# Will this change to a Trainium2 kernel pass its check?

The kernel runs 3 model parts in a row (siglip, confl, internlm) on the 8 cores of one Trainium2 chip. It is written with Tile and Bass and kept as a source tree under src/, which a build step joins into one file. The check builds it, runs it in the instruction-level simulator with the race detector on, and compares the outputs with a reference. The source before the change passes.

## The change

~~~diff
--- a/src/common/sems.py
+++ b/src/common/sems.py
@@ -3,7 +3,7 @@
 vec_in1 vec_in2 vec_in3 qk_pe qk_dve qk_act v_pe
 v_act v_dve res_pe h1_act h1_dve vec_in cst_dve vec_pe vec_dve rot_pe rot_dve
 rot_act tab_pe tab_dve norm_in glu_pe glu_act glu_dve cv_pe cv_dve cv_tr
-cv_act window nb_pe nb_dve ns_dve sent sent0 il_rms il_new il_pt norm_in2 y2_pe y2_act kt_pe kt_act il_pe il_dve il_act il_sq fold_dve il_fold
+cv_act window val_in nb_pe nb_dve ns_dve sent sent0 il_rms il_new il_pt norm_in2 y2_pe y2_act kt_pe kt_act il_pe il_dve il_act il_sq fold_dve il_fold
 fold_pe fold_w fold_k hand_pe y_dve""".split()
 HALVES = ["own_pe", "own_dve", "own_act", "res_in"]
 REMOTE = ["gat0", "gat1", "sct00", "sct01", "sct10", "sct11", "conv", "yout0", "yout1", "yout2", "last", "free", "hello", "rms"]
--- a/src/common/warm.py
+++ b/src/common/warm.py
@@ -2,9 +2,6 @@
     zeros = a["sel"][:, 0, 16:17].broadcast_to([128, 512])
     for _ in range(n):
         nc.tensor.matmul(a.f32(bank), a["ident"][:, :], zeros, start=True, stop=True, skip_group_check=True)
-def shift(nc, a, n, bank):
-    for _ in range(n):
-        nc.tensor.matmul(a.f32(bank, 1), a["ident"][:, :], a["sel"][:, 0, 16:17], start=True, stop=True, skip_group_check=True)
 def table(nc, a, func, i):
     nc.scalar.activation(a["junk"][0:1, i : i + 1], a["ident32"][0:1, 0:1], func)
 
--- a/src/internlm/mix.py
+++ b/src/internlm/mix.py
@@ -29,8 +29,8 @@
         for b in range(half * n, half * n + n, 2):
             part, c = divmod(b, plan.VB)
             if b % plan.KB == 0:
-                for which in (0, 100):
-                    t.wait_ge(*stream.at(plan.VAL[b // plan.KB] + which))
+                for ready in plan.loaded(s, stream, b // plan.KB):
+                    t.wait_ge(*ready)
             for i in range(2):
                 last = b % n == n - 2 and i == 1
                 x = t.matmul(out[:, b % n : b % n + 2, :], a[f"v{part}"][:, c // 2, i, :], weights[:, b // 2, i, :, :], start=False, stop=last, skip_group_check=True)
--- a/src/internlm/plan.py
+++ b/src/internlm/plan.py
@@ -1,5 +1,6 @@
 KEY = range(40, 48)
 VAL = range(50, 58)
+POOL = 4
 W = range(60, 66)
 WO = 66
 KB, KQ, VB = 16, 8, 32
@@ -14,11 +15,19 @@
         stream.load(eng, KEY[c], a["kTc"][:, KB * c : KB * c + KB, :].rearrange("p b e -> p (b e)"), src[c, :, :])
 def values(eng, a, stream, ins, chunks):
     for c in chunks:
-        src = ins["internlm_v_past"][KB * c : KB * c + KB].rearrange("(n z) k (p x) e -> z p (n k) (x e)", z=2, x=2)
-        part, lo = divmod(KB * c, VB)
-        for z in range(2):
-            out = a[f"v{part}"][64 * z : 64 * z + 64, lo // 2 : lo // 2 + KB // 2, :, :].rearrange("p n x e -> p n (x e)")
-            stream.load(eng, VAL[c] + 100 * (1 - z), out, src[z])
+        for z, (out, src) in enumerate(pairs(a, ins, c)):
+            stream.load(eng, VAL[c] + 100 * (1 - z), out, src)
+def pairs(a, ins, c):
+    src = ins["internlm_v_past"][KB * c : KB * c + KB].rearrange("(n z) k (p x) e -> z p (n k) (x e)", z=2, x=2)
+    part, lo = divmod(KB * c, VB)
+    for z in range(2):
+        yield a[f"v{part}"][64 * z : 64 * z + 64, lo // 2 : lo // 2 + KB // 2, :, :].rearrange("p n x e -> p n (x e)"), src[z]
+def values_pool(nc, a, s, ins):
+    for c in range(POOL, 8):
+        for out, src in pairs(a, ins, c):
+            nc.gpsimd.dma_start(out=out, in_=src).then_inc(s.val_in, 16)
+def loaded(s, stream, c):
+    return [(s.val_in, 32 * (c - POOL + 1))] if c >= POOL else [stream.at(VAL[c] + i) for i in (0, 100)]
 def weights(eng, a, stream, ins):
     for i, n in enumerate("qkv"):
         for t in range(2):
--- a/src/prologue.py
+++ b/src/prologue.py
@@ -67,10 +67,6 @@
     iplan.last(nc.sync, a, stream, ins)
     wait(s.gat[0], 6)
     values(3, 4)
-    wait(s.sct[1][1], 6)
-    keys(7, 8)
-    wait(s.gat[1], 7)
-    values(4, 8)
 def columns(nc, a, s, vs, vt, vc):
     ps = a.f32(7, vs.w)
     nc.tensor.wait_ge(s.col_act, 1)
--- a/src/schedule.py
+++ b/src/schedule.py
@@ -10,6 +10,7 @@
 from src.confl import plan as cplan
 from src.confl import qkv as cqkv
 from src.internlm import keys, mix, scores, spread
+from src.internlm import plan as iplan
 from src.internlm import qkv as iqkv
 from src.siglip import attn as sattn
 from src.siglip import chain as schain
@@ -17,7 +18,7 @@
 from src.siglip import start
 ACT = mybir.ActivationFunctionType
 BF = mybir.dt.bfloat16
-def blocks(nc, a, s, stream, vs, vc, full):
+def blocks(nc, a, s, stream, ins, vs, vc, full):
     S, C = (lambda n: a["vecS"][:, vs.col[n] :]), (lambda n: a["vecC"][:, vc.col[n] :])
     C1 = lambda n: C(n)[:, 0:1]
     key = lambda c: keys.chunk(nc, a, s, stream, c, (4, 7))
@@ -127,6 +128,10 @@
     down2(0, 1, {})
     own.seed(nc, a, s, 1, 5, 256)
     up2(1, 0, {2: lambda: got(1, 5, 0.5, True)})
+    nc.scalar.wait_ge(s.sct[1][1], ARRIVE * 6)
+    iplan.keys(nc.scalar, a, stream, ins, (7,))
+    outputs.arrived(nc.scalar, s.yout0, 2)
+    nc.scalar.nop().then_inc(s.fin, 1)
     def last_norm():
         own.average(nc, a, s, 1, 5)
         chain.final(nc, a, s, 1, 5)
@@ -144,6 +149,7 @@
     for send in rest:
         send()
     mix.scatter(nc, a, s)
+    iplan.values_pool(nc, a, s, ins)
     warm(nc, a, 9, 0)
 def tail(nc, a, s, full):
     outputs.send(nc, s, s.yout1, (full[2], a["y1_1"][:, :], 0))
@@ -170,7 +176,7 @@
         start.run(nc, a, s, stream, a["vecS"][:, vs.col["b_q"] :], lambda: prologue.first_columns(nc, a, s, vs), lambda: prologue.columns(nc, a, s, vs, vt, vc),
                   lambda: prologue.small(nc, a, s, stream, ins))
         prologue.bulk(nc, a, s, stream, ins, pid)
-        blocks(nc, a, s, stream, vs, vc, full)
+        blocks(nc, a, s, stream, ins, vs, vc, full)
         tail(nc, a, s, full)
         own.rows(nc, a, s, 0, own.place(a, 0, 5, 256))
         mix.values(nc, a, s, stream)
@@ -182,8 +188,6 @@
         outputs.arrived(nc.scalar, s.yout2, 1)
         nc.scalar.nop().then_inc(s.fin3, 1)
         mix.project(nc, a, s, stream, 7)
-        outputs.arrived(nc.sync, s.yout0, 2)
-        nc.sync.nop().then_inc(s.fin, 1)
         exchange.sent(nc, s)
         nc.gpsimd.wait_ge(s.sent0, outputs.ENGINES.bit_count() * 5)
         nc.gpsimd.wait_ge(s.hello, 16)
--- a/src/siglip/attn.py
+++ b/src/siglip/attn.py
@@ -1,5 +1,4 @@
 from src.common import attention, gains, mlp
-from src.common.warm import shift
 from src.siglip import chain, ff, plan, qkv
 from src.siglip.config import D, DH
 def run(nc, a, s, stream):
@@ -7,7 +6,6 @@
     k = lambda hd: a["kT"][:, hd, :]
     v = lambda c, hd: a["V"][:, c, hd * DH : hd * DH + DH]
     mix = lambda hd, h: a["mixT"][0:DH, hd, h * 256 : h * 256 + 256]
-    shift(nc, a, 45, 2)
     for sem in (s.qk_dve, s.qk_act):
         nc.tensor.wait_ge(sem, 2)
     def fill():
~~~

## Review

The change moves value chunks 4 to 7 onto a gpsimd queue with semaphore val_in, moves key chunk 7 and the yout0 arrival to the scalar engine, and removes the shift matmuls. What does src/schedule.py issue on each engine, and in what order, around the changed places?

~~~text
$ cat -n src/schedule.py | sed -n '88,167p'
88	    key(2)
89	    keep(0, 3)
90	    got(1, 3, 1.0, True)
91	    go(1, 3)
92	    out(1, 3)
93	    keep(1, 3)
94	    for b in range(4):
95	        mlp.free(nc, s, b)
96	    warm(nc, a, 5, 2)
97	    conv.glu(nc, a, s, stream, 0, 5, C1)
98	    warm(nc, a, 4, 2)
99	    conv.glu(nc, a, s, stream, 1, 5, C1)
100	    table(nc, a, ACT.Silu, 4)
101	    nc.tensor.wait_ge(s.kt_act, 6)
102	    conv.taps(nc, a, s)
103	    iqkv.angles(nc, a)
104	    for c in (3, 4):
105	        keys.chunk(nc, a, s, stream, c, (2, 3))
106	    for h in range(2):
107	        own.seed(nc, a, s, h, 4, 256)
108	    nc.tensor.wait_ge(s.kt_act, 10)
109	    conv.norm(nc, a, s, C1)
110	    for j, h in enumerate((1, 0)):
111	        conv.project(nc, a, s, stream, h, (40 + 4 * j, 32 + 2 * j, 8 + 2 * j), {})
112	    ff.fold(nc, a, s, stream, "f2", gains.F2, 2, cplan.F2UP, C("b_f2up")[:, 0:4])()
113	    nc.tensor.wait_ge(s.cv_dve, 4)
114	    for h in (1, 0):
115	        got(h, 4, 1.0, True)
116	        go(h, 4)
117	        out(h, 4)
118	        for c in (5, 6) if h else ():
119	            key(c)
120	        keep(h, 4)
121	    warm(nc, a, 7, 2)
122	    up2 = lambda j, h, hooks: ff.up(nc, a, s, stream, h, "f2", 18 + 4 * j, 6, C("b_f2up"), cplan.F2UP, hooks)
123	    down2 = lambda j, h, hooks, later=None: ff.down(nc, a, s, stream, h, "f2", 18 + 4 * j, (48 + 4 * j, 36 + 4 * j, 12), cplan.F2DOWN, hooks, later)
124	    for t in range(2):
125	        iqkv.fold(nc, a, s, stream, C(f"ilm_g{t}"), t)
126	    up2(0, 1, {})
127	    down2(0, 1, {})
128	    own.seed(nc, a, s, 1, 5, 256)
129	    up2(1, 0, {2: lambda: got(1, 5, 0.5, True)})
130	    def last_norm():
131	        own.average(nc, a, s, 1, 5)
132	        chain.final(nc, a, s, 1, 5)
133	        spread.turn(nc, a, s)
134	    def last_factor():
135	        spread.average(nc, a, s)
136	        spread.factor(nc, a, s)
137	    rest = []
138	    last_norm()
139	    down2(1, 0, {2: last_factor}, rest)
140	    spread.launch(nc, a, s)
141	    key(7)
142	    mix.residual(nc, a, s)
143	    nc.gpsimd.wait_ge(s.gat[1], ARRIVE * 7)
144	    for send in rest:
145	        send()
146	    mix.scatter(nc, a, s)
147	    warm(nc, a, 9, 0)
148	def tail(nc, a, s, full):
149	    outputs.send(nc, s, s.yout1, (full[2], a["y1_1"][:, :], 0))
150	    table(nc, a, ACT.Exp, 5)
151	    iqkv.project(nc, a, s, 7)
152	    iqkv.rotate(nc, a, s)
153	    scores.cached(nc, a, s, lambda: (own.seed(nc, a, s, 0, 5, 256), own.total(nc, a, s, 0, 5, 256)))
154	    scores.softmax(nc, a, s, lambda: own.add(nc, a, s, 0, 5, 256, 0.5))
155	    outputs.arrived(nc.scalar, s.yout1, 1)
156	    nc.scalar.nop().then_inc(s.fin1, 1)
157	def run(tc, ins, outs):
158	    nc = tc.nc
159	    ins = {n: t[(slice(None),) * len(t.shape)] for n, t in ins.items()}
160	    a = Arena(nc, plan.SLAB)
161	    for table in plan.tables():
162	        a.place(table)
163	    s, stream = Sems(tc), Stream(tc)
164	    vs, vc, vt = vectors.Vectors(), vectors.Vectors(), vectors.Vectors()
165	    rows = (outs[0], outs[1][0:256, :], outs[1][256:512, :])
166	    full = [nc.dram_tensor(f"full{i}", list(o.shape), BF) for i, o in enumerate(rows)]
167	    done = {(s.fin, 1): [full[0][:, :]], (s.fin1, 1): [full[2][:, :]], (s.fin3, 1): [full[1][:, :]], (s.fin2, 1): a.listed(None, range(8))}
~~~

The result shows Arena with hand-placed tables, key(7) after spread.launch, and a gpsimd wait on gat[1] at line 143 before the sends and mix.scatter. Which waits and orders does src/prologue.py hold on the sync engine, including the gat[1] and sct[1][1] waits that the change deletes?

~~~text
$ cat -n src/prologue.py | sed -n '1,75p'
1	from src.common import consts, exchange, gains, vectors
2	from src.common.exchange import ARRIVE
3	from src.confl import plan as cplan
4	from src.internlm import plan as iplan
5	from src.siglip import entry, qkv
6	from src.siglip import plan as splan
7	def first(nc, a, s, stream, ins, vs, vc, vt):
8	    pid = nc.scalar.partition_id()
9	    entry.load(nc, a, s, ins, pid)
10	    splan.vectors(vs, ins)
11	    vectors.load(nc.sync, vs, a["rowS"], s.vec_in, slice(splan.FIRST))
12	    splan.load(nc, a, stream, ins)
13	    consts.make(nc, a, s)
14	    exchange.prepare(nc, s)
15	    cplan.vectors(vc, vt, ins)
16	    iplan.vectors(vc, vt, ins)
17	    cplan.vectors_pid(vc, ins, pid)
18	    vectors.load(nc.sync, vs, a["rowS"], s.vec_in1, slice(splan.FIRST, None))
19	    vectors.load(nc.sync, vt, a["rowT"], s.vec_in3)
20	    vectors.load(nc.sync, vc, a["rowC"], s.vec_in2, slice(-cplan.PIDS))
21	    vectors.load(nc.scalar, vc, a["rowC"], s.vec_in2, slice(-cplan.PIDS, None))
22	    here = nc.sync.partition_id()
23	    nc.tensor.wait_ge(s.con_dve, 1)
24	    return here
25	def first_columns(nc, a, s, vs):
26	    ps = a.f32(7, vs.w)
27	    vectors.columns(nc, a, vs, a["rowS"], ps, (s.vec_in, 16 * splan.FIRST), s.vec_pe, slice(0, 18))
28	    nc.scalar.wait_ge(s.vec_pe, 1)
29	    nc.scalar.copy(a["biasA"][:, :], ps[:, 0:9])
30	    nc.scalar.copy(a["gainA"][:, :], ps[:, 9:18]).then_inc(s.col_act, 1)
31	def small(nc, a, s, stream, ins):
32	    for eng in (nc.scalar, nc.gpsimd):
33	        eng.wait_ge(s.gat[1], ARRIVE)
34	    gains.load(nc.gpsimd, a, s, ins)
35	    splan.load_rows(nc, a, stream, ins)
36	    cplan.load_rows(nc, a, stream, ins)
37	def bulk(nc, a, s, stream, ins, pid):
38	    wait = lambda sem, n: nc.sync.wait_ge(sem, ARRIVE * n)
39	    keys = lambda *r: iplan.keys(nc.sync, a, stream, ins, range(*r))
40	    values = lambda *r: iplan.values(nc.sync, a, stream, ins, range(*r))
41	    wait(s.gat[1], 1)
42	    splan.load_rest(nc, a, s, stream, ins)
43	    cplan.load_first(nc, a, stream, ins)
44	    cplan.load(nc, a, stream, ins, cplan.WO)
45	    cplan.load(nc, a, stream, ins, cplan.PW2)
46	    nc.sync.wait_ge(s.vec_pe, 4)
47	    nc.sync.wait_ge(s.window, 1)
48	    keys(0, 3)
49	    wait(s.sct[0][1], 2)
50	    cplan.load(nc, a, stream, ins, cplan.WQ)
51	    keys(3, 4)
52	    wait(s.sct[1][1], 2)
53	    keys(4, 5)
54	    wait(s.sct[0][1], 3)
55	    keys(5, 7)
56	    wait(s.gat[1], 4)
57	    cplan.load_gated(nc, a, s, ins, pid)
58	    iplan.weights(nc.sync, a, stream, ins)
59	    values(0, 2)
60	    cplan.load_norm(nc, a, s, ins)
61	    wait(s.gat[1], 5)
62	    cplan.load_last(nc.sync, a, stream, ins, cplan.F2UP)
63	    values(2, 3)
64	    wait(s.conv, 1)
65	    cplan.load_last(nc.sync, a, stream, ins, cplan.F2DOWN)
66	    wait(s.sct[1][1], 5)
67	    iplan.last(nc.sync, a, stream, ins)
68	    wait(s.gat[0], 6)
69	    values(3, 4)
70	    wait(s.sct[1][1], 6)
71	    keys(7, 8)
72	    wait(s.gat[1], 7)
73	    values(4, 8)
74	def columns(nc, a, s, vs, vt, vc):
75	    ps = a.f32(7, vs.w)
~~~

Lines 70 to 73 show the old order on sync: sct[1][1] at 6 before key chunk 7, gat[1] at 7 before value chunks 4 to 7. Where are the tile kTc, the value tiles and Stream placed or defined, and where are sct[1] and yout0 used?

~~~text
$ grep -rnE 'kTc|"v0"|"v1"|f"v\{|class Stream|class Arena|class Sems|yout0|plan\.KEY|def arrived|def shift|shift\(|qk_act|qk_dve|s\.sct\[1|def scatter' src
src/prologue.py:52:    wait(s.sct[1][1], 2)
src/prologue.py:66:    wait(s.sct[1][1], 5)
src/prologue.py:70:    wait(s.sct[1][1], 6)
src/schedule.py:66:    nc.gpsimd.wait_ge(s.sct[1][1], ARRIVE * 3)
src/schedule.py:83:    outputs.send(nc, s, s.yout0, *((full[0], a[f"y0_{h}"][:, :], h) for h in range(2)))
src/schedule.py:185:        outputs.arrived(nc.sync, s.yout0, 2)
src/internlm/mix.py:17:def scatter(nc, a, s):
src/internlm/mix.py:36:                x = t.matmul(out[:, b % n : b % n + 2, :], a[f"v{part}"][:, c // 2, i, :], weights[:, b // 2, i, :, :], start=False, stop=last, skip_group_check=True)
src/internlm/plan.py:14:        stream.load(eng, KEY[c], a["kTc"][:, KB * c : KB * c + KB, :].rearrange("p b e -> p (b e)"), src[c, :, :])
src/internlm/plan.py:20:            out = a[f"v{part}"][64 * z : 64 * z + 64, lo // 2 : lo // 2 + KB // 2, :, :].rearrange("p n x e -> p n (x e)")
src/internlm/scores.py:21:        x = t.matmul(out[:, b, :], a["kTc"][:, b, :], a["qI"][:, b, :], start=b == 0, stop=b == B - 1, skip_group_check=True)
src/internlm/keys.py:5:    t, out = nc.tensor, a["kTc"][:, plan.KB * c : plan.KB * c + plan.KB, :]
src/internlm/keys.py:7:    t.wait_ge(*stream.at(plan.KEY[c]))
src/common/warm.py:5:def shift(nc, a, n, bank):
src/common/outputs.py:15:def arrived(eng, sem, sends):
src/common/arena.py:6:class Arena:
src/common/stream.py:2:class Stream:
src/common/mlp.py:54:def scatter(nc, a, s, h, u, D, copies):
src/common/plan.py:48:    yield chain(94464, 102656, ("v0", BF, 128, 16, 2, 128))
src/common/plan.py:49:    yield chain(102656, 110848, ("v1", BF, 128, 16, 2, 128))
src/common/plan.py:55:    yield chain(175584, SLAB, ("kTc", BF, 128, 128, 128))
src/common/exchange.py:5:def scatter(nc, s, out, src, sem):
src/common/sems.py:3:vec_in1 vec_in2 vec_in3 qk_pe qk_dve qk_act v_pe
src/common/sems.py:9:REMOTE = ["gat0", "gat1", "sct00", "sct01", "sct10", "sct11", "conv", "yout0", "yout1", "yout2", "last", "free", "hello", "rms"]
src/common/sems.py:10:class Sems:
src/siglip/attn.py:10:    shift(nc, a, 45, 2)
src/siglip/attn.py:11:    for sem in (s.qk_dve, s.qk_act):
src/siglip/attn.py:17:        nc.tensor.wait_ge(s.qk_dve, 4)
src/siglip/qkv.py:47:            t.wait_ge(s.qk_dve, hd + 1)
src/siglip/qkv.py:59:        nc.vector.tensor_scalar(a["qT"][0:DH, hd, cols], ps, b, SCALE, ALU.add, ALU.mult).then_inc(s.qk_dve, 1)
src/siglip/qkv.py:66:        nc.scalar.activation(a["kT"][0:DH, hd, :], ps, ACT.Identity, bias=b).then_inc(s.qk_act, 1)
~~~

Placement is in src/common/plan.py: v0 at 94464 to 102656, v1 to 110848, kTc from 175584. Chunk size 16 and VB 32 mean chunks 4 to 7 fill v2 and v3. Which earlier tiles share the bytes of v2, v3 and the last sixteen batches of kTc?

~~~text
$ cat -n src/common/plan.py | sed -n '1,80p'
1	from concourse import mybir
2	BF, F = mybir.dt.bfloat16, mybir.dt.float32
3	SLAB = 208896
4	def chain(o, end, *items):
5	    out = {}
6	    for name, dtype, *shape in items:
7	        n = 4 if dtype == F else 2
8	        for s in shape[1:]:
9	            n *= s
10	        out[name] = (o, shape, dtype)
11	        o += -(-n // 32) * 32
12	    assert o <= end, (items[0][0], o, end)
13	    return out
14	def constants():
15	    yield chain(0, 2176, ("ident", BF, 128, 128), ("sel", BF, 128, 2, 32), ("gsum", F, 128, 128), ("selg", BF, 4, 128),
16	                ("perm", BF, 128, 128), ("fold", F, 128, 32), ("ident32", F, 128, 128), ("junk", F, 128, 8), ("ones", F, 128, 1), ("parity", F, 128, 2))
17	    yield chain(208352, 208896, ("ones1", F, 1, 128), ("eps", F, 1, 2, 2))
18	    yield chain(2176, 11072, ("biasA", BF, 128, 9), ("gainA", F, 128, 9), ("vecS", F, 128, 64),
19	                ("vecC", F, 128, 64), ("taps", F, 128, 17), ("brow", BF, 4, 8, 288), ("qkvb", F, 128, 6))
20	def owner():
21	    both = lambda name, dtype, n: ((name + "0", dtype, 128, n), (name + "1", dtype, 128, n))
22	    yield chain(11072, 22528, ("xown", F, 128, 2, 288), *both("xn", BF, 288), *both("tmp", F, 288),
23	                *both("hsend", BF, 288), ("st", F, 128, 2, 6), ("mv", F, 128, 2, 2), ("tot", F, 128, 2, 4), ("nw", F, 128, 2, 8),
24	                *both("y0_", BF, 288), *both("y1_", BF, 256), ("y2", BF, 128, 256),
25	                ("selh", BF, 128, 2, 32), ("selgh", BF, 4, 128))
26	def exchange():
27	    both = lambda name, *shape: ((name + "0", BF, *shape), (name + "1", BF, *shape))
28	    yield chain(22528, 55296, *both("hall", 128, 8, 288), *both("part", 128, 2, 1152), *both("recv", 128, 2, 1152), *both("hid", 128, 5, 256))
29	    yield chain(50176, 55296, ("y2all", BF, 128, 8, 256))
30	    yield chain(31744, 40960, ("h1", BF, 128, 9, 512))
31	    yield chain(50176, 55296, ("x64", BF, 64, 1152))
32	def scratch():
33	    yield chain(55296, 67776, ("qT", BF, 128, 2, 512), ("kT", BF, 128, 2, 512), ("V", BF, 128, 4, 144), ("P", BF, 128, 3, 512),
34	                ("PT", BF, 128, 2, 512), ("mixT", BF, 128, 2, 512), ("sm", F, 128, 4, 4))
35	    yield chain(55296, 67776, ("rowS", BF, 1, 5632))
36	    yield chain(67776, 86272, ("cs", BF, 128, 2, 4, 32), ("cexp", BF, 128, 8, 128), ("cosT", BF, 128, 512), ("sinT", BF, 128, 512),
37	                ("swap", BF, 128, 128), ("diag", BF, 128, 15, 128), ("uT", BF, 128, 526), ("qraw", BF, 128, 512), ("kraw", BF, 128, 512),
38	                ("vraw", BF, 128, 2, 256), ("rt", F, 128, 2, 256), ("sig", F, 128, 2, 256), ("cst", F, 128, 4, 6), ("cmv", F, 128, 4, 2),
39	                ("csq", F, 128, 2, 4), ("ctot", F, 128, 2, 4), ("cstall", F, 128, 8, 8), ("cn", BF, 128, 4, 128))
40	    yield chain(68288, 70336, ("inverse", BF, 128, 3, 128))
41	    yield chain(67776, 86272, ("it1", F, 128, 256), ("it2", F, 128, 128), ("rot", F, 128, 128), ("prod", F, 128, 256), ("vT", BF, 128, 128),
42	                ("vN", BF, 128, 128), ("qI", BF, 128, 128, 2), ("sT", F, 128, 256), ("im", F, 128, 6), ("isum", F, 128, 10),
43	                ("iP", F, 128, 2, 129), ("iPz", BF, 128, 2, 2, 2, 64), ("idiag", BF, 128, 2, 128), ("iPT", BF, 128, 2, 64, 2, 2), ("mixI", BF, 128, 2, 128), ("y2o", BF, 128, 256),
44	                ("rms1", F, 128, 1), ("rms", F, 128, 1), ("rscale", F, 128, 1))
45	def weights():
46	    yield chain(86272, 94464, ("normL", BF, 128, 2, 256), ("gcol", BF, 128, 41), ("bcol", BF, 128, 41), ("gain", F, 128, 41))
47	    yield chain(94880, 128480, ("sw_qkv", BF, 128, 3, 9, 144), ("sw_o", BF, 128, 2, 1152), ("sw_up", BF, 128, 9, 538), ("sw_down", BF, 128, 5, 1152))
48	    yield chain(94464, 102656, ("v0", BF, 128, 16, 2, 128))
49	    yield chain(102656, 110848, ("v1", BF, 128, 16, 2, 128))
50	    yield chain(112096, 128480, ("v2", BF, 128, 16, 2, 128), ("v3", BF, 128, 16, 2, 128))
51	    yield chain(128480, 175584, ("cw_f1up", BF, 128, 8, 512), ("cw_f1down", BF, 128, 4, 1024), ("cw_qkv", BF, 128, 3, 8, 128), ("cw_o", BF, 128, 1, 1024),
52	                ("cw_pw1", BF, 128, 2, 8, 128), ("cw_pw2", BF, 128, 1, 1024), ("cw_f2up", BF, 128, 8, 512), ("cw_f2down", BF, 128, 4, 1024))
53	    yield chain(128480, 144864, ("iw_q", BF, 128, 16, 256), ("iw_k", BF, 128, 16, 128), ("iw_v", BF, 128, 16, 128))
54	    yield chain(144864, 153056, ("iw_o", BF, 128, 16, 256))
55	    yield chain(175584, SLAB, ("kTc", BF, 128, 128, 128))
56	    yield chain(191968, 208352, ("rowT", BF, 1, 2048), ("sg_qkv", BF, 128, 3, 9, 144))
57	    yield chain(191968, 201664, ("sg_up", BF, 128, 9, 538))
58	    yield chain(175584, 191968, ("rowC", BF, 1, 4096))
59	def tables():
60	    for part in (constants, owner, exchange, scratch, weights):
61	        yield from part()
~~~

How do the mix.values waits in src/internlm/mix.py run?

~~~text
$ cat -n src/internlm/mix.py | sed -n '1,75p'
1	from src.common import exchange, mlp, outputs
2	from src.common.exchange import ARRIVE
3	from src.common.warm import warm
4	from src.internlm import plan
5	from src.internlm.config import B
6	BANKS = (7, 4)
7	OUT = 0
8	def residual(nc, a, s):
9	    mlp.free(nc, s, 2)
10	    nc.tensor.wait_ge(s.y_dve, 3)
11	    nc.tensor.matmul(a.f32(2, 256), a["perm"][:, :], a["y1_1"][:, :], start=True, stop=True).then_inc(s.y2_pe, 1)
12	    nc.scalar.wait_ge(s.y2_pe, 1)
13	    nc.scalar.copy(a["y2"][:, :], a.f32(2, 256)).then_inc(s.y2_act, 1)
14	    s.pieces[2] = (s.y2_act, 1)
15	def columns(a):
16	    return a["recv1"][:, 0:1, 0:256]
17	def scatter(nc, a, s):
18	    nc.gpsimd.wait_ge(s.y2_act, 1)
19	    exchange.scatter(nc, s, columns(a), a["y2"][:, :].unsqueeze(1), s.free)
20	def values(nc, a, s, stream):
21	    t, n = nc.tensor, B // 2
22	    t.wait_ge(s.il_dve, 7)
23	    t.wait_ge(s.il_act, 5)
24	    weights = a["iPT"][:, :, :, :, :].rearrange("p g n x z -> p n x z g")
25	    for half, bank in enumerate(BANKS):
26	        ps, mine = a.f32(bank, 2 * n), slice(half * n, half * n + n)
27	        out = ps.rearrange("p (g b) -> p b g", g=2)
28	        t.matmul(ps.rearrange("p (g b) -> p g b", g=2), a["vN"][:, :], a["idiag"][:, :, mine], start=True, stop=False, skip_group_check=True)
29	        for b in range(half * n, half * n + n, 2):
30	            part, c = divmod(b, plan.VB)
31	            if b % plan.KB == 0:
32	                for which in (0, 100):
33	                    t.wait_ge(*stream.at(plan.VAL[b // plan.KB] + which))
34	            for i in range(2):
35	                last = b % n == n - 2 and i == 1
36	                x = t.matmul(out[:, b % n : b % n + 2, :], a[f"v{part}"][:, c // 2, i, :], weights[:, b // 2, i, :, :], start=False, stop=last, skip_group_check=True)
37	        x.then_inc(s.il_pe, 1)
38	        eng, copy, sem = ((nc.vector, nc.vector.tensor_copy, s.il_dve), (nc.scalar, nc.scalar.copy, s.il_act))[half]
39	        eng.wait_ge(s.il_pe, 9 + half)
40	        copy(a["mixI"][:, :, mine], ps.rearrange("p (g b) -> p g b", g=2)).then_inc(sem, 1)
41	def gather(nc, a, s):
42	    nc.gpsimd.wait_ge(s.il_dve, 8)
43	    nc.gpsimd.wait_ge(s.il_act, 6)
44	    exchange.gather(nc, s, a["hall0"][:, :, 0:256], a["mixI"][:, :, :].rearrange("p g b -> p (g b)"), s.gat[0])
45	def project(nc, a, s, stream, arrived):
46	    t, ps = nc.tensor, a.f32(OUT, 256)
47	    t.wait_ge(*stream.at(plan.WO))
48	    t.wait_ge(s.free, ARRIVE)
49	    t.matmul(ps, a["ident"][:, :], columns(a)[:, 0, :], start=True, stop=False, skip_group_check=True)
50	    warm(nc, a, 10, 1)
51	    t.wait_ge(s.gat[0], ARRIVE * arrived)
52	    for k in range(16):
53	        r, g = divmod(k, 2)
54	        x = t.matmul(ps, a["hall0"][:, r, g * 128 : g * 128 + 128], a["iw_o"][:, k, :], start=False, stop=k == 15, skip_group_check=True)
55	    x.then_inc(s.il_pe, 1)
56	    nc.vector.wait_ge(s.il_pe, 11)
57	    nc.vector.tensor_copy(a["y2o"][:, :], ps).then_inc(s.il_dve, 1)
58	    nc.gpsimd.wait_ge(s.il_dve, 9)
59	    outputs.send_columns(nc, s, a["y2all"], a["y2o"][:, :], s.last)
~~~

The tables put v2 and v3 at 112096 to 128480, inside the sw_ chain, and kTc chunk 7 at 204256 to 208352, above the ends of rowT and sg_qkv (203840) and of sg_up (201664). Hazards: val_in counts 32, 64, 96 met by other chunks' transfers, pool order, stale weights under v2 and v3, engine blocking. How does the stream module count its loads?

~~~text
$ grep -rnE '.*' src/common/stream.py
1:RING = 16
2:class Stream:
3:    def __init__(self, tc):
4:        self.ring, self.place = [tc.alloc_semaphore(f"load{i}") for i in range(RING)], {}
5:    def at(self, key):
6:        i = self.place[key]
7:        return self.ring[i % RING], 16 * (i // RING + 1)
8:    def load(self, eng, key, out, in_):
9:        assert key not in self.place, key
10:        i = self.place[key] = len(self.place)
11:        if i >= RING:
12:            eng.wait_ge(self.ring[i % RING], 16 * (i // RING))
13:        eng.dma_start(out=out, in_=in_).then_inc(self.ring[i % RING], 16)
~~~

In lib/concourse, which lines speak of a semaphore race, or of DMA transfers of one queue completing in order?

~~~text
$ grep -rnE '[Ss]emaphore.?[Rr]ace|SemRace|sem_race|race_detect|in.order.*(dma|DMA|queue)|(dma|DMA|queue).*(in.order|out.of.order|FIFO|fifo)' lib/concourse
(library or docs, not printed)
~~~

The stream module hands out sixteen ring semaphores in turn, and from the seventeenth load on each load first waits for the load sixteen earlier, so no two outstanding loads share a count; val_in does share one. The lib search pointed to race_detector.pyi line 42. Which docs lines state rules for several DMA transfers incrementing one semaphore?

~~~text
$ grep -rnE '[Ss]emaphore.?[Rr]ace|different increments|same semaphore|share.{0,20}semaphore|(dma|DMA|queue|ring).{0,80}(in order|out of order|FIFO|any order|unordered)|(in order|out of order|any order).{0,80}(dma|DMA|queue)' docs
(library or docs, not printed)
~~~

Still open for val_in: how the detector treats a wait at 32 while six more transfers on the same gpsimd queue may add to it. What does race_detector.pyi, around its line 42, say of a semaphore race?

~~~text
$ cat -n lib/concourse/race_detector.pyi | sed -n '1,80p'
(library or docs, not printed)
~~~

The detector stub gave class names but no rule for shared counts. The docs search pointed to engines/05-dma-engines.md lines 131, 152 and 425; line 152 warns that a partial wait can pass early when two transfers in flight share a semaphore. Does that page exempt a gpsimd queue?

~~~text
$ cat -n docs/trainium-docs/engines/05-dma-engines.md | sed -n '128,160p'
(library or docs, not printed)
~~~

Line 152 says a wait at 16 times k plus 16 may pass before transfer k landed if transfer k plus 1 is in flight on the same semaphore, and lines 149 and 152 exempt no software-generated queue, so the val_in hazard stands open. Which docs lines say what the race detector reports, SemaphoreRace or a data race, for such a wait?

~~~text
$ grep -rnE 'SemaphoreRace|[Rr]ace detector|detector.{0,60}(semaphore|increment|DMA)|RaceCondition' docs
(library or docs, not printed)
~~~

Which comments in bass_interp.py or elsewhere in lib/concourse describe ambiguous increments, a count reached by another transfer, or the raising of SemaphoreRace?

~~~text
$ grep -rnE 'SemaphoreRace|same semaphore|ambiguous.{0,40}(sem|wait|incr)|(share|shared).{0,30}semaphore|(semaphore|increment).{0,60}(in flight|any order|either order|out of order|not ordered|unordered)' lib/concourse
(library or docs, not printed)
~~~

The lib and docs lines did not show which error class the detector raises for a shared count; the rule itself rests on line 152 of engines/05-dma-engines.md. v2 and v3 bytes and key chunk 7 are closed, while yout0 and shift remain partly open. Does the run report the val_in sharing?

## Verdict

1. The change moves value chunks 4 to 7 from sync to gpsimd, replaces their ring slots by val_in, moves key chunk 7 and the yout0 arrival to scalar, and drops the shift matmuls.
2. Stale weights: v2 and v3 lie at 112096 to 128480 inside the sw_ region (src/common/plan.py 47, 50). Sync waited for gat[1] at 7 (src/prologue.py 72); gpsimd waits for the same count at src/schedule.py 143, ahead of values_pool. The guard is kept.
3. Key chunk 7 starts at 175584 + 112 * 256 = 204256, above rowT's start 191968 plus 4096 plus sg_qkv's 7776, which is 203840. Scalar keeps the sct[1][1] wait at 6, and the load is traced before key(7) at line 141. The bytes are closed.
4. Scalar blocking on sct[1][1] and yout0 is open, since the senders' side was not read; likely harmless. Dropping shift is also open; likely only warm-up.
5. Each old load had its own ring slot and waited for the load sixteen earlier (src/common/stream.py 11 to 13). Now eight transfers of 16 share val_in without waits between them, and the tensor engine waits for 32, 64, 96 and 128. Transfers of chunk 5 can supply part of the 32 before chunk 4 has landed. The page on DMA engines, line 152, describes this failure.
6. This weighs most: the waits at 32, 64 and 96 can be met by different increments. The detector likely reports a semaphore race.

Forecast: semaphore race.

## The check

~~~text
tile_stack_siglip_confl_internlm.py: 42 modules, 1675 lines
E   concourse.bass_interp.WorkerRaceCondition: Worker process crashed during simulation: 1 (exit code 1), 2 (exit code 1), 4 (exit code 1), 6 (exit code 1), 7 (exit code 1), 8 (exit code 1)
E   Worker 1 raised bass_rust.SemaphoreRace: PE (I-4686) waits for semaphore $154 val_in >= 32, which can be met by Pool (I-3936) (incremented it to 16), Pool (I-3937) (incremented it to 32) and also by Pool (I-3941) (incremented it to 96), Pool (I-3942) (incremented it to 112): on hardware the wait may pass after either.
E   (The other workers' errors are in this exception's `raised`, and on stderr.)
1 failed
~~~

## Finding the cause

The run reports SemaphoreRace: PE waits for val_in at 32, which Pool's first two increments reach and later ones too, to 96 and 112. How does src/common/sems.py allocate its names, and does it have lists to hold one semaphore per chunk?

~~~text
$ cat -n src/common/sems.py | sed -n '1,40p'
1	LOCAL = """zero up_pe up_act dn_pe dn_act dn_dve at_s at_m at_e at_r at_p at_t
2	at_c at_v at_x con_pool con_dve col_act fin fin1 fin2 fin3 pw_in
3	vec_in1 vec_in2 vec_in3 qk_pe qk_dve qk_act v_pe
4	v_act v_dve res_pe h1_act h1_dve vec_in cst_dve vec_pe vec_dve rot_pe rot_dve
5	rot_act tab_pe tab_dve norm_in glu_pe glu_act glu_dve cv_pe cv_dve cv_tr
6	cv_act window val_in nb_pe nb_dve ns_dve sent sent0 il_rms il_new il_pt norm_in2 y2_pe y2_act kt_pe kt_act il_pe il_dve il_act il_sq fold_dve il_fold
7	fold_pe fold_w fold_k hand_pe y_dve""".split()
8	HALVES = ["own_pe", "own_dve", "own_act", "res_in"]
9	REMOTE = ["gat0", "gat1", "sct00", "sct01", "sct10", "sct11", "conv", "yout0", "yout1", "yout2", "last", "free", "hello", "rms"]
10	class Sems:
11	    def __init__(self, tc):
12	        for n in LOCAL:
13	            setattr(self, n, tc.alloc_semaphore(n))
14	        for n in HALVES:
15	            setattr(self, n, [tc.alloc_semaphore(f"{n}{h}") for h in range(2)])
16	        for n in REMOTE:
17	            setattr(self, n, tc.alloc_semaphore(n, fresh=True))
18	        self.sends = 0
19	        self.pieces = {}
20	        self.gat, self.sct = (self.gat0, self.gat1), ((self.sct00, self.sct01), (self.sct10, self.sct11))
~~~

Do the other workers in check.log name a different semaphore or another kind of error, besides worker 1's val_in at 32?

~~~text
$ grep -rnE 'raised|Race|waits for semaphore|Error' check.log
30:bass_rust.SemaphoreRace: PE (I-4686) waits for semaphore $154 val_in >= 32, which can be met by Pool (I-3936) (incremented it to 16), Pool (I-3937) (incremented it to 32) and also by Pool (I-3942) (incremented it to 112), Pool (I-3943) (incremented it to 128): on hardware the wait may pass after either.
44:bass_rust.SemaphoreRace: PE (I-4686) waits for semaphore $154 val_in >= 32, which can be met by Pool (I-3936) (incremented it to 16), Pool (I-3937) (incremented it to 32) and also by Pool (I-3942) (incremented it to 112), Pool (I-3943) (incremented it to 128): on hardware the wait may pass after either.
58:bass_rust.SemaphoreRace: PE (I-4686) waits for semaphore $154 val_in >= 32, which can be met by Pool (I-3936) (incremented it to 16), Pool (I-3937) (incremented it to 32) and also by Pool (I-3942) (incremented it to 112), Pool (I-3943) (incremented it to 128): on hardware the wait may pass after either.
72:bass_rust.SemaphoreRace: PE (I-4686) waits for semaphore $154 val_in >= 32, which can be met by Pool (I-3936) (incremented it to 16), Pool (I-3937) (incremented it to 32) and also by Pool (I-3942) (incremented it to 112), Pool (I-3943) (incremented it to 128): on hardware the wait may pass after either.
86:bass_rust.SemaphoreRace: PE (I-4686) waits for semaphore $154 val_in >= 32, which can be met by Pool (I-3936) (incremented it to 16), Pool (I-3937) (incremented it to 32) and also by Pool (I-3942) (incremented it to 112), Pool (I-3943) (incremented it to 128): on hardware the wait may pass after either.
100:bass_rust.SemaphoreRace: PE (I-4686) waits for semaphore $154 val_in >= 32, which can be met by Pool (I-3936) (incremented it to 16), Pool (I-3937) (incremented it to 32) and also by Pool (I-3941) (incremented it to 96), Pool (I-3942) (incremented it to 112): on hardware the wait may pass after either.
114:E   concourse.bass_interp.WorkerRaceCondition: Worker process crashed during simulation: 1 (exit code 1), 2 (exit code 1), 4 (exit code 1), 6 (exit code 1), 7 (exit code 1), 8 (exit code 1)
115:E   Worker 1 raised bass_rust.SemaphoreRace: PE (I-4686) waits for semaphore $154 val_in >= 32, which can be met by Pool (I-3936) (incremented it to 16), Pool (I-3937) (incremented it to 32) and also by Pool (I-3941) (incremented it to 96), Pool (I-3942) (incremented it to 112): on hardware the wait may pass after 
116:E   (The other workers' errors are in this exception's `raised`, and on stderr.)
~~~

Which lines in src/ use val_in, POOL, loaded or values_pool, so that an edit to the counts reaches each user?

~~~text
$ grep -rnE 'val_in|POOL|loaded\(|values_pool|\.VAL\b' src
src/schedule.py:47:    tables.loaded(nc, s, stream)
src/schedule.py:152:    iplan.values_pool(nc, a, s, ins)
src/internlm/mix.py:32:                for ready in plan.loaded(s, stream, b // plan.KB):
src/internlm/plan.py:3:POOL = 4
src/internlm/plan.py:25:def values_pool(nc, a, s, ins):
src/internlm/plan.py:26:    for c in range(POOL, 8):
src/internlm/plan.py:28:            nc.gpsimd.dma_start(out=out, in_=src).then_inc(s.val_in, 16)
src/internlm/plan.py:29:def loaded(s, stream, c):
src/internlm/plan.py:30:    return [(s.val_in, 32 * (c - POOL + 1))] if c >= POOL else [stream.at(VAL[c] + i) for i in (0, 100)]
src/common/sems.py:6:cv_act window val_in nb_pe nb_dve ns_dve sent sent0 il_rms il_new il_pt norm_in2 y2_pe y2_act kt_pe kt_act il_pe il_dve il_act il_sq fold_dve il_fold
src/confl/tables.py:32:def loaded(nc, s, stream):
src/siglip/chain.py:4:def loaded(nc, s, stream):
src/siglip/attn.py:26:    chain.loaded(nc, s, stream)
~~~

All six printed worker errors name val_in at 32, and grep shows val_in at src/internlm/plan.py lines 28 and 30 and the name list. A semaphore per chunk would leave 32 as the total of each. Does the rest of src/schedule.py list the semaphores anywhere that an added name must also join?

~~~text
$ cat -n src/schedule.py | sed -n '160,205p'
160	    scores.softmax(nc, a, s, lambda: own.add(nc, a, s, 0, 5, 256, 0.5))
161	    outputs.arrived(nc.scalar, s.yout1, 1)
162	    nc.scalar.nop().then_inc(s.fin1, 1)
163	def run(tc, ins, outs):
164	    nc = tc.nc
165	    ins = {n: t[(slice(None),) * len(t.shape)] for n, t in ins.items()}
166	    a = Arena(nc, plan.SLAB)
167	    for table in plan.tables():
168	        a.place(table)
169	    s, stream = Sems(tc), Stream(tc)
170	    vs, vc, vt = vectors.Vectors(), vectors.Vectors(), vectors.Vectors()
171	    rows = (outs[0], outs[1][0:256, :], outs[1][256:512, :])
172	    full = [nc.dram_tensor(f"full{i}", list(o.shape), BF) for i, o in enumerate(rows)]
173	    done = {(s.fin, 1): [full[0][:, :]], (s.fin1, 1): [full[2][:, :]], (s.fin3, 1): [full[1][:, :]], (s.fin2, 1): a.listed(None, range(8))}
174	    with tc.tile_critical(name="layers", done=done):
175	        pid = prologue.first(nc, a, s, stream, ins, vs, vc, vt)
176	        start.run(nc, a, s, stream, a["vecS"][:, vs.col["b_q"] :], lambda: prologue.first_columns(nc, a, s, vs), lambda: prologue.columns(nc, a, s, vs, vt, vc),
177	                  lambda: prologue.small(nc, a, s, stream, ins))
178	        prologue.bulk(nc, a, s, stream, ins, pid)
179	        blocks(nc, a, s, stream, ins, vs, vc, full)
180	        tail(nc, a, s, full)
181	        own.rows(nc, a, s, 0, own.place(a, 0, 5, 256))
182	        mix.values(nc, a, s, stream)
183	        mix.gather(nc, a, s)
184	        own.average(nc, a, s, 0, 5)
185	        chain.final(nc, a, s, 0, 5)
186	        nc.gpsimd.wait_ge(s.y_dve, 4)
187	        outputs.send(nc, s, s.yout2, (full[1], a["y1_0"][:, :], 0))
188	        outputs.arrived(nc.scalar, s.yout2, 1)
189	        nc.scalar.nop().then_inc(s.fin3, 1)
190	        mix.project(nc, a, s, stream, 7)
191	        exchange.sent(nc, s)
192	        nc.gpsimd.wait_ge(s.sent0, outputs.ENGINES.bit_count() * 5)
193	        nc.gpsimd.wait_ge(s.hello, 16)
194	        outputs.arrived(nc.gpsimd, s.last, 1)
195	        nc.gpsimd.nop().then_inc(s.fin2, 1)
196	    for i in (0, 2, 1):
197	        outputs.store(nc.sync, rows[i], full[i], pid < 1)
198	    nc.sync.dma_start(out=outs[2][:, :], in_=a["y2all"][:, :, :].rearrange("p q w -> p (q w)"), cond=pid < 1)
~~~

What limit, if any, does lib/concourse/tile.py set on the number of semaphores that alloc_semaphore may hand out?

~~~text
$ grep -rnE 'def alloc_semaphore|out of semaphores|no semaphore|free semaphores|semaphores left|NUM_.*SEM' lib/concourse/tile.py
(library or docs, not printed)
~~~

src/schedule.py lists just fin, fin1, fin3 and fin2 in done at line 173, so an added semaphore needs no entry there; the tile.py lines showed no limit on alloc_semaphore. Does the check pass with one val_in semaphore for each pool chunk, keeping the two transfers of a chunk on one?

The message names PE's wait for val_in at 32, met by Pool increments to 16 and 32 and also by later ones, to 96 and 112. values_pool (src/internlm/plan.py 25 to 28) issues two transfers of 16 for each of chunks 4 to 7 without waiting, all on val_in, and loaded (line 30) asks for 32, 64, 96 and 128. By the message, later transfers' increments can meet the wait too, so 32 does not prove that chunk 4 landed. The change set this off by replacing the ring slots of src/common/stream.py with val_in. With one semaphore per chunk, 32 = 2 * 16 is the whole count of its two transfers.

~~~diff
--- a/src/common/sems.py
+++ b/src/common/sems.py
@@ -3,7 +3,7 @@
 vec_in1 vec_in2 vec_in3 qk_pe qk_dve qk_act v_pe
 v_act v_dve res_pe h1_act h1_dve vec_in cst_dve vec_pe vec_dve rot_pe rot_dve
 rot_act tab_pe tab_dve norm_in glu_pe glu_act glu_dve cv_pe cv_dve cv_tr
-cv_act window val_in nb_pe nb_dve ns_dve sent sent0 il_rms il_new il_pt norm_in2 y2_pe y2_act kt_pe kt_act il_pe il_dve il_act il_sq fold_dve il_fold
+cv_act window nb_pe nb_dve ns_dve sent sent0 il_rms il_new il_pt norm_in2 y2_pe y2_act kt_pe kt_act il_pe il_dve il_act il_sq fold_dve il_fold
 fold_pe fold_w fold_k hand_pe y_dve""".split()
 HALVES = ["own_pe", "own_dve", "own_act", "res_in"]
 REMOTE = ["gat0", "gat1", "sct00", "sct01", "sct10", "sct11", "conv", "yout0", "yout1", "yout2", "last", "free", "hello", "rms"]
@@ -15,6 +15,7 @@
             setattr(self, n, [tc.alloc_semaphore(f"{n}{h}") for h in range(2)])
         for n in REMOTE:
             setattr(self, n, tc.alloc_semaphore(n, fresh=True))
+        self.val_in = [tc.alloc_semaphore(f"val_in{i}") for i in range(4)]
         self.sends = 0
         self.pieces = {}
         self.gat, self.sct = (self.gat0, self.gat1), ((self.sct00, self.sct01), (self.sct10, self.sct11))
--- a/src/internlm/plan.py
+++ b/src/internlm/plan.py
@@ -25,9 +25,9 @@
 def values_pool(nc, a, s, ins):
     for c in range(POOL, 8):
         for out, src in pairs(a, ins, c):
-            nc.gpsimd.dma_start(out=out, in_=src).then_inc(s.val_in, 16)
+            nc.gpsimd.dma_start(out=out, in_=src).then_inc(s.val_in[c - POOL], 16)
 def loaded(s, stream, c):
-    return [(s.val_in, 32 * (c - POOL + 1))] if c >= POOL else [stream.at(VAL[c] + i) for i in (0, 100)]
+    return [(s.val_in[c - POOL], 32)] if c >= POOL else [stream.at(VAL[c] + i) for i in (0, 100)]
 def weights(eng, a, stream, ins):
     for i, n in enumerate("qkv"):
         for t in range(2):
~~~

The check likely passes. Each val_in semaphore gets two increments of 16 and a wait at 32, so no other chunk can meet it. A remaining risk is the scalar engine's yout0 wait, whose sender side was not read, or the dropped shift matmuls.

~~~text
tile_stack_siglip_confl_internlm.py: 42 modules, 1676 lines
Relative error of output 0 in the simulator: 3.753e-03
Relative error of output 1 in the simulator: 5.231e-03
Relative error of output 2 in the simulator: 6.570e-03
1 passed
~~~

The fix was run again with one part left out at a time (lines of the changed kernel):
- src/common/sems.py:6: not needed, the check passes without it.
- src/common/sems.py:18: needed; without it: E   TypeError: 'bass_rust.SemaphoreHandle' object is not subscriptable
- src/internlm/plan.py:28: needed; without it: E   TypeError: 'list' object is not an instance of 'SemaphoreHandle'
- src/internlm/plan.py:30: needed; without it: E   TypeError: 'list' object is not an instance of 'SemaphoreHandle'

What is left of the fix, which passes:

~~~diff
--- a/src/common/sems.py
+++ b/src/common/sems.py
@@ -15,6 +15,7 @@
             setattr(self, n, [tc.alloc_semaphore(f"{n}{h}") for h in range(2)])
         for n in REMOTE:
             setattr(self, n, tc.alloc_semaphore(n, fresh=True))
+        self.val_in = [tc.alloc_semaphore(f"val_in{i}") for i in range(4)]
         self.sends = 0
         self.pieces = {}
         self.gat, self.sct = (self.gat0, self.gat1), ((self.sct00, self.sct01), (self.sct10, self.sct11))
--- a/src/internlm/plan.py
+++ b/src/internlm/plan.py
@@ -25,9 +25,9 @@
 def values_pool(nc, a, s, ins):
     for c in range(POOL, 8):
         for out, src in pairs(a, ins, c):
-            nc.gpsimd.dma_start(out=out, in_=src).then_inc(s.val_in, 16)
+            nc.gpsimd.dma_start(out=out, in_=src).then_inc(s.val_in[c - POOL], 16)
 def loaded(s, stream, c):
-    return [(s.val_in, 32 * (c - POOL + 1))] if c >= POOL else [stream.at(VAL[c] + i) for i in (0, 100)]
+    return [(s.val_in[c - POOL], 32)] if c >= POOL else [stream.at(VAL[c] + i) for i in (0, 100)]
 def weights(eng, a, stream, ins):
     for i, n in enumerate("qkv"):
         for t in range(2):
~~~

## Why

In src/internlm/plan.py, values_pool issued eight gpsimd transfers for value chunks 4 to 7, two per chunk, each adding 16 to the one semaphore val_in, with no wait between them. In src/internlm/mix.py the tensor engine waited, through loaded, for 32, 64, 96 and 128. The run raised SemaphoreRace on PE's wait at 32: Pool's first two increments could meet it, and so could later ones. With one val_in semaphore per chunk and a wait at 32, the check passed, the rest of the change still in place.

For these value loads, the shared count failed where later transfers could also meet the wait; what held was a count made up of one chunk's two transfers, or a ring slot whose next load waited for the previous load in that slot.

Read before the verdict: src/schedule.py:88-167, src/prologue.py:1-75, src/common/plan.py:1-80, src/internlm/mix.py:1-75, lib/concourse/race_detector.pyi:1-80, docs/trainium-docs/engines/05-dma-engines.md:128-160.
